# Will this change to a Trainium2 kernel pass its check?

The kernel runs 4 model parts in a row (lintf, samvit, mingru, tinystar) on the 8 cores of one Trainium2 chip. It is written with Tile and Bass and kept as a source tree under src/, which a build step joins into one file. The check builds it, runs it in the instruction-level simulator with the race detector on, and compares the outputs with a reference. The source before the change passes.

## The change

~~~diff
--- a/src/common/consts.py
+++ b/src/common/consts.py
@@ -1,3 +1,5 @@
+from src.common import mm
+from src.common.arena import bank
 from src.common.kit import BF, F32, OP, P
 PLAN = [
     ("const", "ident", [P, P], BF),
@@ -7,11 +9,15 @@
     ("const", "eps5", [P, 1], F32),
     ("const", "eps6", [P, 1], F32),
 ]
+def warm(k, s, n, b, after=(), cols=512):
+    row = k.t["ones"][:, 0:1].broadcast_to([P, cols])
+    mm.chain(s.pe, ((bank(k, b, [P, cols]), k.t["ones"][:], row) for _ in range(n)), after=after)
+    s.holds(k.t["ones"], k.banks[b])
 def make(k, s):
     ident, swap, ones, ones_bd = (k.t[n] for n in ("ident", "swap", "ones", "ones_bd"))
     a = s.pool.memset(ident[:], 0.0)
     a = s.pool.affine_select(ident[:], ident[:], [[-1, P]], OP.not_equal, 1.0, base=0, channel_multiplier=1, after=[a])
-    s.dve.memset(ones[:], 1.0)
+    first = s.dve.memset(ones[:], 1.0)
     s.dve.memset(k.t["eps5"][:], 1e-5)
     s.dve.memset(k.t["eps6"][:], 1e-6)
     b = s.dve.memset(ones_bd[:], 0.0)
@@ -20,4 +26,5 @@
     s.dve.tensor_copy(swap[:, 0:64], ident[:, 64:128], after=[a])
     s.dve.tensor_copy(swap[:, 64:128], ident[:, 0:64])
     s.holds(ident, swap, ones, ones_bd, k.t["eps5"], k.t["eps6"])
+    return first
 
--- a/src/common/norm.py
+++ b/src/common/norm.py
@@ -6,12 +6,15 @@
 def inverse_root(k, s, out, var, scale, eps, after, last=()):
     m = s.act.activation(out, var, ACT.Ln, bias=k.t[eps][:], scale=scale, after=after, last=last)
     return s.act.activation(out, out, ACT.Exp, scale=-0.5, after=[m])
+def reciprocal(k, s, out, in_, eps, after, last=()):
+    m = s.act.activation(out, in_, ACT.Ln, bias=k.t[eps][:] if eps else 0.0, after=after, last=last)
+    return s.act.activation(out, out, ACT.Exp, scale=-1.0, after=[m])
 def affine(s, who, out, in_, g, b, after):
     if who == "act":
         return s.act.activation(out, in_, ACT.Identity, bias=0.0 if b is None else b, scale=g, after=after)
     lane = s.dve if who == "dve" else s.pool
     return lane.tensor_scalar(out, in_, g, b, OP.mult, *([] if b is None else [OP.add]), after=after)
-def feature_norm(k, s, tag, x, xb, h, kts, width, eps, gain, shift, banks, after, share=("dve", "act")):
+def feature_norm(k, s, tag, x, xb, h, kts, width, eps, gain, shift, banks, after, share=("dve", "act", "pool")):
     _, nd, n = x.shape
     sq, t, rstd = k.t[f"{tag}_sq"], k.t[f"{tag}_t"], k.t[f"{tag}_rstd"]
     src, m = x, after[0]
--- a/src/common/section.py
+++ b/src/common/section.py
@@ -26,6 +26,7 @@
         self.done, self.held = {}, []
         self.lanes = [Lane(n, getattr(k, n), k.sems[n], self.done) for n in NAMES]
         self.pe, self.act, self.dve, self.pool = self.lanes
+        self.sp = Lane("sp", k.sp, None, self.done)
     def holds(self, *tensors):
         self.held += [t[:] for t in tensors]
     def close(self):
--- a/src/common/vectors.py
+++ b/src/common/vectors.py
@@ -2,8 +2,8 @@
 from src.common.arena import bank
 from src.common.kit import BF, F32, P
 ROWS = {
-    "lintf": (("lintf_g_a", 4), ("lintf_b_a", 4), ("lintf_b_k", 4), ("lintf_b_v", 4), ("lintf_b_q", 4), ("lintf_b_o", 4),
-              ("lintf_g_m", 4), ("lintf_b_m", 4), ("lintf_b_mup", 16), ("lintf_b_mdown", 4)),
+    "first": (("lintf_g_a", 4), ("lintf_b_a", 4), ("lintf_b_k", 4), ("lintf_b_v", 4)),
+    "lintf": (("lintf_b_q", 4), ("lintf_b_o", 4), ("lintf_g_m", 4), ("lintf_b_m", 4), ("lintf_b_mup", 16), ("lintf_b_mdown", 4)),
     "samvit": (("samvit_g_a", 6), ("samvit_b_a", 6), ("samvit_b_q", 6), ("samvit_b_k", 6), ("samvit_b_v", 6), ("samvit_b_o", 6),
                ("samvit_g_m", 6), ("samvit_b_m", 6), ("samvit_b_up", 12), ("samvit_b_down", 6)),
     "mingru": (("mingru_g_a", 4), ("mingru_b_u", 1), ("mingru_b_f", 1), ("mingru_b_o", 4), ("mingru_g_m", 4)),
--- a/src/lintf/config.py
+++ b/src/lintf/config.py
@@ -3,5 +3,5 @@
 KT = 4
 HT = 16
 EPS = "eps5"
-DEN_EPS = 1e-6
+DEN_EPS = "eps6"
 
--- a/src/lintf/mix.py
+++ b/src/lintf/mix.py
@@ -1,4 +1,4 @@
-from src.common import mm
+from src.common import mm, norm
 from src.common.arena import bank
 from src.common.kit import OP, P
 from src.lintf import plan
@@ -21,9 +21,8 @@
     m = mm.chain(s.pe, [(den, k.t["ones_bd"][:], qk[:].rearrange("p a b -> p (a b)"))], after=[m])
     n = mm.chain(s.pe, ((num[:, i, :], k.t["lin_sbd"][:, i, :], q[:, i, cols]) for i in range(KT)), after=[top, low])
     flat = r[:].rearrange("p a b -> p (a b)")
-    m = s.dve.tensor_scalar_add(flat, den, DEN_EPS, after=[m], last=[k.banks[b["den"]]])
-    m = s.dve.reciprocal(flat, flat, after=[m])
+    m = norm.reciprocal(k, s, flat, den, DEN_EPS, [m], last=[k.banks[b["den"]]])
     m = s.dve.tensor_tensor(mix[:], num, r[:], OP.mult, after=[m, n], last=[k.banks[b["num"]]])
-    s.holds(q, qk, r, k.t["lin_sbd"], k.t["lin_ksum"], k.t["ones_bd"])
+    s.holds(q, qk, r, k.t["lin_sbd"], k.t["lin_ksum"], k.t["ones_bd"], k.t[DEN_EPS])
     return m
 
--- a/src/lintf/norm_in.py
+++ b/src/lintf/norm_in.py
@@ -3,11 +3,13 @@
 from src.common.kit import BF, OP, P
 from src.lintf import plan
 from src.lintf.config import EPS, KT
-def run(k, s):
-    x, st, mv, rs, xn, h = (k.t["lin_" + n] for n in ("x", "st", "mv", "rs", "xn", "h"))
+def stats(k, s):
+    x, st, mv, rs = (k.t["lin_" + n] for n in ("x", "st", "mv", "rs"))
     a = s.dve.bn_stats(st[:], x[:])
     a = s.dve.bn_aggr(mv[:], st[:], after=[a])
-    m = norm.inverse_root(k, s, rs[:], mv[:, 1:2], 1.0, EPS, [a])
+    return norm.inverse_root(k, s, rs[:], mv[:, 1:2], 1.0, EPS, [a])
+def run(k, s, m):
+    x, st, mv, rs, xn, h = (k.t["lin_" + n] for n in ("x", "st", "mv", "rs", "xn", "h"))
     ready = []
     for g in range(2):
         at = slice(g * 256, g * 256 + 256)
@@ -18,7 +20,7 @@
             j = 2 * g + i
             g_, b_ = vectors.column(k, "lintf_g_a", j), vectors.column(k, "lintf_b_a", j)
             ready.append(norm.affine(s, ("dve", "act")[g], h[:, j, :], tp[:, i, :], g_, b_, [b]))
-    s.holds(x, st, mv, rs, xn, h, *(k.banks[b] for b in plan.TP), k.t["ident"], k.t["cols_lintf"], k.t[EPS])
+    s.holds(x, st, mv, rs, xn, h, *(k.banks[b] for b in plan.TP), k.t["ident"], k.t["cols_first"], k.t[EPS])
     assert len(ready) == KT
     return ready
 
--- a/src/lintf/state.py
+++ b/src/lintf/state.py
@@ -28,5 +28,5 @@
         copy(part[0:64, at, 0:64], sp[0:64, :, 0:64], after=[m])
         copy(part[64:128, at, 0:64], sp[64:128, :, 64:128])
         copy(part[:, at, 64:65], sp[:, :, 128:129])
-    s.holds(k.t["lin_h"], kk, v, part, tmp, k.t["vec_lintf"], k.t["ident"], k.slot_of["lin_wk"], *(k.banks[b] for b in (plan.K, plan.V, *plan.STATE)))
+    s.holds(k.t["lin_h"], kk, v, part, tmp, k.t["vec_first"], k.t["ident"], k.slot_of["lin_wk"], *(k.banks[b] for b in (plan.K, plan.V, *plan.STATE)))
 
--- a/src/mingru/stats.py
+++ b/src/mingru/stats.py
@@ -6,8 +6,8 @@
 def fold_gain(k, s):
     w = k.w["min_w3"]
     for kt in range(KT):
-        s.pool.tensor_scalar(w[:, kt], w[:, kt], vectors.column(k, "mingru_g_a", kt), None, OP.mult)
-    s.pool.tensor_scalar(k.t["min_halfb"][:], vectors.column(k, "mingru_b_f"), 1.5, 0.5, OP.add, OP.mult)
+        s.dve.tensor_scalar(w[:, kt], w[:, kt], vectors.column(k, "mingru_g_a", kt), None, OP.mult)
+    s.dve.tensor_scalar(k.t["min_halfb"][:], vectors.column(k, "mingru_b_f"), 1.5, 0.5, OP.add, OP.mult)
     s.holds(k.slot_of["min_w3"], k.t["min_halfb"], k.t["cols_mingru"])
 def roots(k, s):
     y, sq, rs = k.t["sam_y"], k.t["min_ssq"], k.t["min_srs"]
--- a/src/samvit/attention.py
+++ b/src/samvit/attention.py
@@ -1,4 +1,4 @@
-from src.common import mm
+from src.common import mm, norm
 from src.common.arena import bank
 from src.common.kit import ACT, BF, OP, P, X
 from src.samvit import plan
@@ -31,7 +31,7 @@
         md = mm.chain(s.pe, [(den[a : a + 64], k.t["ones"][:, a : a + 64], pt[:, :, a : a + 64])], after=flat)
     for a in (0, 64):
         m = mm.chain(s.pe, ((out[a : a + 64, i, :], v[:, 128 * i + a : 128 * i + a + 64], pt[:, i, a : a + 64]) for i in range(KT)))
-    md = s.dve.reciprocal(rinv[:], den, after=[md], last=[k.banks[plan.DEN]])
+    md = norm.reciprocal(k, s, rinv[:], den, None, [md], last=[k.banks[plan.DEN]])
     m = s.dve.tensor_tensor(mix[:], out, rinv[:], OP.mult, after=[m, md], last=[k.banks[plan.MIX]])
     s.holds(*(k.t["sam_" + n] for n in ("q", "k", "v", "pb", "mx", "p", "pt", "rinv", "rev")), k.t["ident"], k.t["ones"])
     return m
--- a/src/samvit/bias.py
+++ b/src/samvit/bias.py
@@ -1,8 +1,8 @@
 from concourse.bass import AP
 from src.common.kit import OP, P
-def load(k, queue):
+def load(k, queue, pid):
     pb, table = k.t["sam_pb"], k.ins["samvit_pos_bias"][:, :].tensor
-    odd = k.pid % 2
+    odd = pid % 2
     for a in range(2):
         for other in range(2):
             at = a * 1023 + (512 - odd * 128 if other else 448)
--- a/src/schedule.py
+++ b/src/schedule.py
@@ -30,30 +30,38 @@
         k = Kit(tc, ins, outs)
         es.enter_context(arena.placed(k, PLANS, SLOTS))
         k.gathers = outputs.gathers(k)
-        k.pid = k.nc.partition_id()
         es.enter_context(exchange.opened(k, k.gathers))
         es.enter_context(tc.manual_schedule())
         stream = Stream(k)
-        loads = iter([*lin_loads.loads(ins), *sam_loads.loads(ins), *min_loads.loads(ins), *tin_loads.loads(ins)])
+        loads = [*lin_loads.loads(ins), *sam_loads.loads(ins), *min_loads.loads(ins), *tin_loads.loads(ins)]
+        loads.insert(16, tin_loads.past(ins, "k"))
+        loads.insert(22, tin_loads.past(ins, "v"))
+        loads = iter(loads)
         take = lambda n: stream.run(next(loads) for _ in range(n))
         setup.first(k)
+        take(3)
+        vectors.load(k, "samvit", k.sp)
+        take(7)
+        vectors.load(k, "mingru", k.sp)
+        vectors.load(k, "tinystar", k.sp)
         take(6)
         setup.zeros(k)
-        setup.later(k)
-        take(10)
         lintf(k, take)
         samvit(k, take)
         mingru(k, take)
         tinystar(k, take)
 def lintf(k, take):
     with section(k, "lin_in") as s:
-        state.run(k, s, norm_in.run(k, s))
-    take(1)
+        stats = norm_in.stats(k, s)
+        vectors.columns(k, s, "first", 7)
+        state.run(k, s, norm_in.run(k, s, stats))
     exchange.all_gather(k, "state", k.t["lin_parts"][:], k.t["lin_part"][:].rearrange("p a b -> p (a b)"), "R p c -> S p R c")
     with section(k, "lin_q") as s:
         query.run(k, s)
-    with section(k, "sam_cols") as s:
-        vectors.columns(k, s, "samvit", 7)
+        consts.warm(k, s, 8, 1)
+    for name, b in (("lintf", 2), ("samvit", 3)):
+        with section(k, f"cols_{name}") as s:
+            vectors.columns(k, s, name, b)
     with section(k, "lin_state") as s:
         marks = mix.state(k, s)
         xf, ready = lin_second.attend(k, s, 1, mix.mixed(k, s, 1, *marks))
@@ -85,11 +93,9 @@
     exchange.pair_swap(k, "hidden_in", [(k.t["sam_hh"][:, 1], k.t["sam_hh"][:, 0])])
     lintf_first_half(k, 1)
     outputs.send(k, "y0", 0)
-    take(4)
+    take(2)
     with section(k, "sam_mlp") as s:
         sam_second.mlp(k, s)
-    take(4)
-    outputs.store(k, "y0")
     exchange.pair_swap(k, "sums", [(k.t["sam_recv"][:], k.t["sam_send"][:])])
     tables.use(k, "ln_exp")
     with section(k, "min_cols") as s:
@@ -98,7 +104,6 @@
         stats.fold_gain(k, s)
     with section(k, "sam_finish") as s:
         sam_second.finish(k, s)
-    take(1)
 def mingru(k, take):
     flat = "p a b -> p (a b)"
     exchange.all_gather(k, "x", k.t["min_x"][:], k.t["sam_y"][:, 0:4, :].rearrange(flat), "R p c -> S p R c")
@@ -114,15 +119,19 @@
     outputs.send(k, "y1")
     with section(k, "min_gates") as s:
         gates.run(k, s)
+    take(3)
+    outputs.store(k, "y0")
     tables.use(k, "ln_exp")
     exchange.all_to_all(k, "z", k.t["min_z"][:], k.t["min_zs"][:].rearrange(flat), "R p (S c) -> S p R c")
     with section(k, "min_own") as s:
         own.run(k, s)
     with section(k, "tin_turn") as s:
         tin_keys.turn(k, s, range(6))
+    with section(k, "min_second") as s:
+        marks = min_second.attend(k, s)
+        min_second.mlp(k, s, *marks)
+    take(5)
     outputs.store(k, "y1")
-    with section(k, "min_second") as s:
-        min_second.mlp(k, s, *min_second.attend(k, s))
     tables.use(k, "ln_exp")
 def tinystar(k, take):
     flat = "p a b -> p (a b)"
--- a/src/setup.py
+++ b/src/setup.py
@@ -4,28 +4,24 @@
 from src.samvit import bias as sam_bias
 from src.tinystar import keys as tin_keys
 def first(k):
-    x = k.t["lin_x"]
+    for name in vectors.ROWS:
+        k.dve.memset(k.t[f"vec_{name}"][:], 0.0)
+    vectors.load(k, "first", k.sp)
+    pid, x = k.act.partition_id(), k.t["lin_x"]
     for half in range(2):
-        k.sp.dma_start(out=x[half * 64 : half * 64 + 64, :], in_=k.ins["lintf_x"][ds(k.pid * 64 + half * 512, 64), :])
-    with section(k, "consts") as s:
-        consts.make(k, s)
-    k.pool.memset(k.t["vec_lintf"][:], 0.0)
+        k.act.dma_start(out=x[half * 64 : half * 64 + 64, :], in_=k.ins["lintf_x"][ds(pid * 64 + half * 512, 64), :])
     vectors.load(k, "lintf", k.act)
     tables.use(k, "ln_exp")
-    k.pool.memset(k.t["lin_v"][:, :, 128:129], 1.0)
-    with section(k, "lin_cols") as s:
-        vectors.columns(k, s, "lintf", 7)
-    k.pool.memset(k.t["lin_sbd"][:], 0.0)
+    with section(k, "consts") as s:
+        consts.warm(k, s, 16, 0, [consts.make(k, s)])
+    k.dve.memset(k.t["lin_v"][:, :, 128:129], 1.0)
+    k.dve.memset(k.t["lin_sbd"][:], 0.0)
+    sam_bias.load(k, k.act, pid)
 def zeros(k):
-    for name in ("vec_samvit", "vec_mingru", "vec_tinystar", "sam_q"):
-        k.pool.memset(k.t[name][:], 0.0)
+    k.pool.memset(k.t["sam_q"][:], 0.0)
     with section(k, "reversal") as s:
         sam_bias.reversal(k, s)
     with section(k, "masks") as s:
         tin_keys.masks(k, s)
-def later(k):
-    vectors.load(k, "samvit", k.sp)
-    sam_bias.load(k, k.sp)
-    vectors.load(k, "mingru", k.sp)
-    vectors.load(k, "tinystar", k.sp)
+    k.pid = k.pool.partition_id()
 
--- a/src/tinystar/attention.py
+++ b/src/tinystar/attention.py
@@ -1,4 +1,4 @@
-from src.common import mm
+from src.common import mm, norm
 from src.common.arena import bank
 from src.common.kit import ACT, BF, OP, P, X
 from src.tinystar import plan
@@ -52,7 +52,7 @@
     mms += [(out[:, c * 24 : c * 24 + 24], tail[:, c, :], p[:, 5, c * 24 : c * 24 + 24], [ready[5]]) for c in range(PAIRS)]
     md = mm.chain(s.pe, ((den, k.t["ones"][:, 0:64], p[:, j, :], [ready[j]]) for j in range(7)))
     m = mm.chain(s.pe, mms + [(out, vn[:], p[:, 6, :], [new_value])])
-    md = s.dve.reciprocal(rinv[:], den, after=[md], last=[k.banks[plan.DEN]])
+    md = norm.reciprocal(k, s, rinv[:], den, None, [md], last=[k.banks[plan.DEN]])
     cut = lambda t, u: t[:, :].rearrange("p (b t u) -> p u t b", u=2, t=KT)[:, u]
     odd = s.dve.tensor_tensor(low[:], cut(out, 1), cut(rinv, 1), OP.mult, after=[m, md])
     even = s.dve.tensor_tensor(mix[0:64], cut(out, 0), cut(rinv, 0), OP.mult, last=[k.banks[plan.MIX]])
--- a/src/tinystar/loads.py
+++ b/src/tinystar/loads.py
@@ -3,10 +3,10 @@
     main = whole(past[:, 0, 0:640, :].rearrange("b (p j) e -> p b (j e)", j=5), 12, 320)
     tail = past[:, 0, 640:704, :].rearrange("(c a) p e -> a p c e", a=2)
     return main, ([(lambda v, a=a: v[a * 64 : a * 64 + 64], tail[a]) for a in range(2)], (6, 64))
+def past(ins, c):
+    main, tail = cache(ins[f"tinystar_{c}_past"])
+    return [(f"tin_{c}", main), (f"tin_{c}_tail", tail)]
 def loads(ins):
-    for c in "kv":
-        main, tail = cache(ins[f"tinystar_{c}_past"])
-        yield [(f"tin_{c}", main), (f"tin_{c}_tail", tail)]
     yield [("tin_wq", cols(ins["tinystar_w_q"]))]
     yield [("tin_wk", cols(ins["tinystar_w_k"])), ("tin_wv", cols(ins["tinystar_w_v"]))]
     yield [("tin_wo", cols(ins["tinystar_w_o"]))]
~~~

## Review

The change moves loads, adds warm-up matmuls, and moves k.pid; schedule.py is the file that the change edits most. What is the order of the first sections, exchanges and loads before the change?

~~~text
$ cat -n src/schedule.py | sed -n '1,80p'
1	from contextlib import ExitStack
2	from src import outputs, setup
3	from src.common import arena, consts, exchange, rows, tables, vectors
4	from src.common.kit import Kit
5	from src.common.section import section
6	from src.common.stream import Stream
7	from src.lintf import loads as lin_loads
8	from src.lintf import mix, norm_in, query, state
9	from src.lintf import plan as lin_plan
10	from src.lintf import second as lin_second
11	from src.mingru import gates, own, stats
12	from src.mingru import loads as min_loads
13	from src.mingru import plan as min_plan
14	from src.mingru import second as min_second
15	from src.samvit import attention as sam_attention
16	from src.samvit import loads as sam_loads
17	from src.samvit import plan as sam_plan
18	from src.samvit import project_in
19	from src.samvit import second as sam_second
20	from src.tinystar import attention as tin_attention
21	from src.tinystar import keys as tin_keys
22	from src.tinystar import loads as tin_loads
23	from src.tinystar import plan as tin_plan
24	from src.tinystar import queries
25	from src.tinystar import second as tin_second
26	SLOTS = 16
27	PLANS = (consts.PLAN, vectors.PLAN, lin_plan.TENSORS, sam_plan.TENSORS, min_plan.TENSORS, tin_plan.TENSORS)
28	def run(tc, ins, outs):
29	    with ExitStack() as es:
30	        k = Kit(tc, ins, outs)
31	        es.enter_context(arena.placed(k, PLANS, SLOTS))
32	        k.gathers = outputs.gathers(k)
33	        k.pid = k.nc.partition_id()
34	        es.enter_context(exchange.opened(k, k.gathers))
35	        es.enter_context(tc.manual_schedule())
36	        stream = Stream(k)
37	        loads = iter([*lin_loads.loads(ins), *sam_loads.loads(ins), *min_loads.loads(ins), *tin_loads.loads(ins)])
38	        take = lambda n: stream.run(next(loads) for _ in range(n))
39	        setup.first(k)
40	        take(6)
41	        setup.zeros(k)
42	        setup.later(k)
43	        take(10)
44	        lintf(k, take)
45	        samvit(k, take)
46	        mingru(k, take)
47	        tinystar(k, take)
48	def lintf(k, take):
49	    with section(k, "lin_in") as s:
50	        state.run(k, s, norm_in.run(k, s))
51	    take(1)
52	    exchange.all_gather(k, "state", k.t["lin_parts"][:], k.t["lin_part"][:].rearrange("p a b -> p (a b)"), "R p c -> S p R c")
53	    with section(k, "lin_q") as s:
54	        query.run(k, s)
55	    with section(k, "sam_cols") as s:
56	        vectors.columns(k, s, "samvit", 7)
57	    with section(k, "lin_state") as s:
58	        marks = mix.state(k, s)
59	        xf, ready = lin_second.attend(k, s, 1, mix.mixed(k, s, 1, *marks))
60	        tables.use(k, "gelu")
61	        lin_second.mlp(k, s, 1, xf, ready)
62	    tables.use(k, "ln_exp")
63	def lintf_first_half(k, part, marks=None):
64	    if part == 0:
65	        with section(k, "lin_attend0") as s:
66	            return lin_second.attend(k, s, 0, mix.mixed(k, s, 0, None, None, None))
67	    with section(k, "lin_mlp0") as s:
68	        m = lin_second.mlp(k, s, 0, None, [None] * 4)
69	        rows.to_rows(k, s, k.t["lin_y0"], k.t["lin_rows0"][:], lin_plan.REST[0]["rows"], [m])
70	        s.holds(k.t["lin_rows0"], k.t["ident"])
71	def samvit(k, take):
72	    with section(k, "sam_kv") as s:
73	        project_in.keys_values(k, s)
74	    exchange.pair_swap(k, "kv", [(k.t["sam_k"][:, 1], k.t["sam_k"][:, 0]), (k.t["sam_v"][64:128, :], k.t["sam_v"][0:64, :])])
75	    with section(k, "sam_q") as s:
76	        project_in.queries(k, s)
77	        rows.to_rows(k, s, k.t["lin_y1"], k.t["lin_rows1"][:], lin_plan.REST[1]["rows"])
78	        s.holds(k.t["lin_rows1"], k.t["lin_y1"])
79	    outputs.send(k, "y0", 1)
80	    lintf_first_half(k, 0)
~~~

arena.py is the place that likely puts tensors, banks and slots. What are the placement code and the slot size?

~~~text
$ grep -rnE '^' src/common/arena.py
1:from contextlib import contextmanager
2:from src.common.kit import BF, F32, P
3:PRIVATE = ("const", "recv", "keys")
4:SHARED = ("even", "odd")
5:SLOT = 4608
6:def size_of(shape, dtype):
7:    n = 4 if dtype == F32 else 2
8:    for s in shape[1:]:
9:        n *= s
10:    return (n + 31) // 32 * 32
11:def layout(plans, slots):
12:    end = {r: 0 for r in PRIVATE + SHARED}
13:    spots = {}
14:    for plan in plans:
15:        at = {r: end[r] if r in PRIVATE else 0 for r in end}
16:        for region, name, shape, dtype, *over in plan:
17:            assert name not in spots, name
18:            if over:
19:                spots[name] = spots[over[0]]
20:                continue
21:            spots[name] = (region, at[region])
22:            at[region] += size_of(shape, dtype)
23:        for r in end:
24:            end[r] = max(end[r], at[r])
25:    base, total = {}, slots * SLOT * 2
26:    for r in PRIVATE + SHARED:
27:        base[r], total = total, total + end[r]
28:    return {name: base[region] + at for name, (region, at) in spots.items()}, total
29:@contextmanager
30:def placed(k, plans, slots):
31:    nc = k.nc
32:    spots, total = layout(plans, slots)
33:    with nc.sbuf_tensor("arena", [P, total // 2], BF) as arena:
34:        base = nc.lookup_mloc(arena).addr
35:        for plan in plans:
36:            for _, name, shape, dtype, *_ in plan:
37:                k.t[name] = nc.alloc_sbuf_tensor_at(name, list(shape), dtype, offset=base + spots[name])
38:        k.slots = [nc.alloc_sbuf_tensor_at(f"slot{i}", [P, SLOT], BF, offset=base + i * SLOT * 2) for i in range(slots)]
39:        k.banks = [nc.alloc_psum_tensor(f"bank{i}", [P, 512], F32) for i in range(8)]
40:        yield
(51 lines in all)
~~~

The placement code was shown: slots lie first, then five regions, with even and odd reset for each plan. Moving k.pid to setup.zeros may leave earlier users without it; where is pid used?

~~~text
$ grep -rnE 'pid|partition_id' src
src/samvit/bias.py:5:    odd = k.pid % 2
src/schedule.py:33:        k.pid = k.nc.partition_id()
src/common/rank0.py:22:                k.cc.remote_dma(dst, src, remote_sem=k.cc_sem[name], pid=to.peer_pid, routing_id=to.peer_routing_id, dma_engine_mask=to.peer_dma_mask)
src/common/exchange.py:34:            k.cc.remote_dma(dst, src, remote_sem=k.cc_sem[name], pid=peer.peer_pid, routing_id=peer.peer_routing_id, dma_engine_mask=peer.peer_dma_mask)
src/setup.py:9:        k.sp.dma_start(out=x[half * 64 : half * 64 + 64, :], in_=k.ins["lintf_x"][ds(k.pid * 64 + half * 512, 64), :])
src/mingru/own.py:6:    s.pool.tensor_copy(own[:, :, 0:FIRST], xt[:, :, ds(k.pid * FIRST, FIRST)], after=[m])
src/mingru/own.py:7:    s.pool.tensor_copy(own[:, :, FIRST:N], xt[:, :, ds(k.pid * LAST + (T - 8 * LAST), LAST)])
~~~

Moving store y0 beyond send y1 could mix semaphores between them. How does rank0.py count and wait for each send and store?

~~~text
$ grep -rnE '^' src/common/rank0.py
1:from concourse import mybir
2:from concourse.libnrt import ArmIdentity
3:from concourse.replica_groups import get_cc_xor_peer_info
4:from src.common.plan import CORES
5:POOL, SP = mybir.EngineType.Pool, mybir.EngineType.SP
6:def peer(arm):
7:    return get_cc_xor_peer_info(arm.logical, arm.logical % CORES)
8:def increments(sends):
9:    arms = [ArmIdentity(i, n=128) for i in range(128)]
10:    chips = {}
11:    for arm in arms:
12:        if arm.logical % CORES:
13:            chips[arm.logical // CORES] = chips.get(arm.logical // CORES, 0) + peer(arm).peer_dma_mask.bit_count()
14:    assert len(set(chips.values())) == 1, chips
15:    return sends * chips.popitem()[1]
16:def send(k, name, pieces):
17:    for arm in k.tc.SwitchCoreId([POOL], n=128):
18:        rank = arm.logical % CORES
19:        if rank:
20:            to = peer(arm)
21:            for dst, src in pieces(rank):
22:                k.cc.remote_dma(dst, src, remote_sem=k.cc_sem[name], pid=to.peer_pid, routing_id=to.peer_routing_id, dma_engine_mask=to.peer_dma_mask)
23:def store(k, name, gather, sends, own, others):
24:    for arm in k.tc.SwitchCoreId([POOL, SP], n=128):
25:        if arm.logical % CORES == 0:
26:            k.cc.wait_inc(k.cc_sem[name], increments(sends), acquire=[gather[:, :]])
27:            for dst, src in (*own, *others):
28:                k.sp.dma_start(out=dst, in_=src)
~~~

outputs.py calls rank0 and has the parts for y0 to y3. What does a store read?

~~~text
$ grep -rnE '^' src/outputs.py
1:from src.common import rank0
2:from src.common.kit import BF
3:from src.mingru.config import FIRST, LAST
4:SHAPES = {"y0": (1024, 512), "y1": (512, 768), "y2": (320, 512), "y3": (96, 768)}
5:def gathers(k):
6:    return {name: k.nc.dram_tensor(f"{name}_all", list(shape), BF) for name, shape in SHAPES.items()}
7:def parts(k, name):
8:    if name == "y0":
9:        return [(lambda r, h=h: h * 512 + r * 64, k.t[f"lin_rows{h}"][:]) for h in (0, 1)]
10:    if name == "y1":
11:        return [(lambda r: r * 64, k.t["sam_rows"][:])]
12:    if name == "y2":
13:        rows = k.t["min_rows"]
14:        return [(lambda r: r * FIRST, rows[0:FIRST]), (lambda r: 8 * FIRST + r * LAST, rows[FIRST:])]
15:    return [(lambda r: r * 12, k.t["tin_rows"][:])]
16:def send(k, name, which=None):
17:    gather = k.gathers[name]
18:    chosen = parts(k, name) if which is None else [parts(k, name)[which]]
19:    rank0.send(k, name, lambda r: [(gather[at(r) : at(r) + rows.shape[0], :], rows) for at, rows in chosen])
20:def store(k, name):
21:    out, gather, own, others = k.outs[int(name[1])], k.gathers[name], [], []
22:    for at, rows in parts(k, name):
23:        n = rows.shape[0]
24:        own.append((out[at(0) : at(0) + n, :], rows))
25:        others.append((out[at(1) : at(8), :], gather[at(1) : at(8), :]))
26:    rank0.store(k, name, gather, len(own), own, others)
~~~

The lin_in section now also holds a bank 7 transpose, and lin_q a warm-up on bank 1. What are the bank numbers and tensor regions of the lintf plan?

~~~text
$ grep -rnE '^' src/lintf/plan.py
1:from src.common.kit import BF, F32, P
2:TENSORS = [
3:    ("even", "lin_x", [P, 512], BF),
4:    ("even", "lin_st", [P, 6], F32),
5:    ("even", "lin_mv", [P, 2], F32),
6:    ("even", "lin_rs", [P, 1], F32),
7:    ("even", "lin_xn", [P, 512], BF),
8:    ("even", "lin_h", [P, 4, P], BF),
9:    ("even", "lin_min", [P, 512], F32),
10:    ("even", "lin_k", [P, 512], BF),
11:    ("even", "lin_v", [P, 4, 129], BF),
12:    ("even", "lin_part", [P, 4, 65], BF),
13:    ("recv", "lin_parts", [P, 8, 260], BF),
14:    ("even", "lin_q", [P, 4, P], BF),
15:    ("even", "lin_sbd", [P, 4, P], BF),
16:    ("even", "lin_ksum", [P, 4, 1], F32),
17:    ("even", "lin_qk", [P, 4, 64], BF),
18:    ("even", "lin_r", [P, 4, 64], F32, "lin_xn"),
19:    ("even", "lin_mix", [P, 4, 64], BF),
20:    ("even", "lin_x2", [P, 4, 64], F32),
21:    ("even", "lin_x2b", [P, 4, 64], BF),
22:    ("even", "lin_sq", [P, 4, 64], BF),
23:    ("even", "lin_c", [P, 4, 64], F32),
24:    ("even", "lin_t", [P, 4, 64], F32, "lin_v"),
25:    ("even", "lin_rstd", [P, 64], F32),
26:    ("even", "lin_hn", [P, 4, 64], BF),
27:    ("even", "lin_hid", [P, 16, 64], BF, "lin_min"),
28:    ("even", "lin_y0", [P, 4, 64], BF),
29:    ("even", "lin_y1", [P, 4, 64], BF),
30:    ("even", "lin_rows0", [64, 512], BF, "lin_k"),
31:    ("even", "lin_rows1", [64, 512], BF, "lin_h"),
32:]
33:TP, K, V, STATE, Q, TOTAL = (0, 1), 2, 3, (4, 5), 6, 7
34:REST = {1: dict(den=0, num=1, out=2, norm=(3, 4), up=(5, 6), down=7, rows=0), 0: dict(den=0, num=1, out=2, norm=(3, 0), up=(1, 2), down=3, rows=0)}
~~~

The lintf plan put lin_rows0 on lin_k and lin_rows1 on lin_h in region even; store y0, now after min_gates, reads both. Which mingru tensors lie in even, at which offsets?

~~~text
$ grep -rnE '^' src/mingru/plan.py
1:from src.common.kit import BF, F32, P
2:TENSORS = [
3:    ("recv", "min_x", [P, 8, 256], BF),
4:    ("recv", "min_r", [P, 8, 64], F32),
5:    ("recv", "min_z", [P, 8, 40], BF),
6:    ("odd", "min_ssq", [P, 4, 64], BF),
7:    ("odd", "min_srs", [P, 64], F32),
8:    ("even", "min_xt", [P, 4, 320], BF),
9:    ("even", "min_own", [P, 4, 40], BF),
10:    ("const", "min_halfb", [P, 1], F32),
11:    ("even", "min_f", [P, 320], F32),
12:    ("even", "min_u", [P, 320], F32),
13:    ("even", "min_s", [P, 320], F32),
14:    ("even", "min_keep", [P, 320], F32),
15:    ("even", "min_shut", [P, 320], F32),
16:    ("even", "min_trail", [P, 320], F32),
17:    ("even", "min_zs", [P, 8, 40], BF),
18:    ("even", "min_x2", [P, 4, 40], F32),
19:    ("even", "min_x2b", [P, 4, 40], BF),
20:    ("even", "min_sq", [P, 4, 40], BF),
21:    ("even", "min_t", [P, 4, 40], F32),
22:    ("even", "min_rstd", [P, 40], F32),
23:    ("even", "min_h", [P, 4, 40], BF),
24:    ("even", "min_act", [P, 12, 40], F32, "min_f"),
25:    ("even", "min_hid", [P, 12, 40], BF, "min_keep"),
26:    ("even", "min_y", [P, 4, 40], BF),
27:    ("even", "min_rows", [40, 512], BF),
28:]
29:STATS = 3
30:F, U, Y = 4, 5, 6
31:OUT, NORM = 7, (None, 0)
32:GATE, UP, DOWN, ROWS = 1, 2, 3, 4
~~~

The lintf plan keeps its work tensors in even. Which tensors does gates.py write before the moved store y0, as the mingru tensors there decide the overlap?

~~~text
$ grep -rnE '^' src/mingru/gates.py
1:from src.common import mm, vectors
2:from src.common.arena import bank
3:from src.common.kit import ACT, OP, P
4:from src.mingru import plan
5:from src.mingru.config import FIRST, FROM, KT, LAST, T
6:def project(k, s):
7:    x, w = k.t["min_x"], k.w["min_w3"]
8:    marks = []
9:    for b, i in ((plan.F, 2), (plan.U, 1), (plan.Y, 0)):
10:        out = bank(k, b, [P, T])
11:        marks.append(mm.chain(s.pe, ((out, w[:, kt, i, :], x[:, 0:FROM, kt * 64 : kt * 64 + 64]) for kt in range(KT))))
12:    s.holds(x, k.slot_of["min_w3"])
13:    return marks
14:def run(k, s):
15:    f, u, sd, keep, shut, trail, zs = (k.t["min_" + n] for n in ("f", "u", "s", "keep", "shut", "trail", "zs"))
16:    mf, mu, my = project(k, s)
17:    r = k.t["min_r"][:, 0:FROM, :].rearrange("p r c -> p (r c)")
18:    full = lambda b: bank(k, b, [P, T])
19:    m = s.dve.tensor_tensor(f[:], full(plan.F), r, OP.mult, after=[mf], last=[k.banks[plan.F]])
20:    m = s.act.activation(f[:], f[:], ACT.Tanh, bias=k.t["min_halfb"][:], scale=0.5, after=[m])
21:    ms = s.pool.tensor_scalar(shut[:], f[:], -0.5, 0.5, OP.mult, OP.add, after=[m])
22:    mu = s.dve.tensor_tensor(u[:], full(plan.U), r, OP.mult, after=[mu], last=[k.banks[plan.U]])
23:    my = s.dve.tensor_tensor(sd[:], full(plan.Y), r, OP.mult, after=[my], last=[k.banks[plan.Y]])
24:    mk = s.dve.tensor_scalar(keep[:], f[:], 0.5, 0.5, OP.mult, OP.add, after=[m])
25:    my = s.act.activation(sd[:], sd[:], ACT.Silu, after=[my])
26:    mu = s.dve.scalar_tensor_tensor(u[:], u[:], vectors.column(k, "mingru_b_u"), shut[:], OP.add, OP.mult, after=[mu, ms])
27:    m = s.dve.tensor_tensor_scan(trail[:], keep[:], u[:], 0.0, OP.mult, OP.add, after=[mk, mu])
28:    s.dve.wait(m, my)
29:    for lo, n, a in ((0, FIRST, 0), (8 * FIRST, LAST, FIRST)):
30:        cut = lambda t: t[:, lo : lo + 8 * n].rearrange("p (s c) -> p s c", s=8)
31:        s.dve.tensor_tensor(zs[:, :, a : a + n], cut(trail), cut(sd), OP.mult)
32:    s.holds(f, u, sd, keep, shut, trail, zs, k.t["min_r"], k.t["min_halfb"], k.t["cols_mingru"])
~~~

The even offsets sum to lin_rows1 at 2144 to 3168 and lin_rows0 at 5216 to 6240; min_f is 2880 to 4160, min_u 4160 to 5440, min_s 5440 to 6720, which dve writes before the moved store. The overlap of lin_rows0 and lin_rows1 with the mingru tensors stands on printed plans. The docs are asked: what do they say a read of bytes owned by another tensor does?

~~~text
$ grep -rnE 'uninit|stale|unwritten|overlap|no longer|overwritten|another tensor' docs
(library or docs, not printed)
~~~

The docs grep pointed to docs/trainium-docs/programming-models/02-tile.md line 154, on aliases at shared bytes. What does it say of ordering aliased reads after writes?

~~~text
$ cat -n docs/trainium-docs/programming-models/02-tile.md | sed -n '140,185p'
(library or docs, not printed)
~~~

Docs line 154 is on how accesses to aliases are ordered around a section with done=, and line 184 on the order of issue under manual_schedule. Does the simulator track which tensor last owned bytes that are read?

~~~text
$ grep -rnE '(never|not) written|overlap-kill|last writer|owner of|written through|wrote .* tensor|uninitiali|another (tensor|memory)|different tensor|clobber|evicted' lib/concourse
(library or docs, not printed)
~~~

The grep pointed to lib/concourse/bass_interp_rust.pyi lines 461 to 465: reads of bytes last written through another tensor raise by default. The overlap of lin_rows0 and lin_rows1 with min_f, min_u and min_s stays. Does the check raise on the store y0 read?

## Verdict

1. The change moves outputs.store "y0" from before the "sums" exchange to after min_gates. Its own part reads lin_rows0 and lin_rows1 on rank 0 (outputs.py lines 8-9, 24; rank0.py lines 25-28).
2. Region even restarts at 0 for each plan (arena.py line 15). lin_rows1 lies on lin_h, 1024+32+32+32+1024 = 2144 to 3168; lin_rows0 on lin_k, 2144+1024+2048 = 5216 to 6240. In mingru, min_f is 2560+320 = 2880 to 4160, min_u to 5440, min_s to 6720.
3. Before, the store preceded every line of gates.py. Now gates.py lines 19, 22 and 23 write these tiles first. In program order the store follows the overwrite. bass_interp_rust.pyi lines 461 and 462 say that such a read raises while check_uninitialized_reads is on, which is its default. This hazard weighs most and should fire as a bad read.
4. Banks: in lin_in, bank 7 is outside TP, K, V, STATE. Warm bank 1 is not Q (6). This hazard is closed.
5. k.pid's later user is pool in own.py, and bias gets act's pid. This hazard is closed.

Forecast: bad read.

## The check

~~~text
tile_stack_lintf_samvit_mingru_tinystar.py: 48 modules, 1361 lines
E   concourse.bass_interp.WorkerFailure: Worker process crashed during simulation: 1 (exit code 1)
E   Worker 1 raised RuntimeError: Attempt to read data for sbuf tensor timed_kernel/lin_rows0_137 (id: 50) accessed memory that's potentially conflicting with
E     - timed_kernel/min_u_176 (debug: Some(OpDebugInfo(OpDebugInfoData { op_name: None, tensorizer_id: None, filename: Some("tile_stack_lintf_samvit_mingru_tinystar.py"), lineno: Some(97), bass_funcname: Some("common_arena__placed"), kernel_name: Some("test_tile_stack_lintf_samvit_mingru_tinystar:timed_kernel"), 
E     - timed_kernel/min_s_177 (debug: Some(OpDebugInfo(OpDebugInfoData { op_name: None, tensorizer_id: None, filename: Some("tile_stack_lintf_samvit_mingru_tinystar.py"), lineno: Some(97), bass_funcname: Some("common_arena__placed"), kernel_name: Some("test_tile_stack_lintf_samvit_mingru_tinystar:timed_kernel"), 
E    [len(self.mem_ids) = 154]
E   caused by RuntimeError: in instruction I-2597: OpDebugInfo(OpDebugInfoData { op_name: None, tensorizer_id: None, filename: Some("tile_stack_lintf_samvit_mingru_tinystar.py"), lineno: Some(207), bass_funcname: Some("common_rank0__store"), kernel_name: Some("test_tile_stack_lintf_samvit_mingru_tinystar:timed_kernel"), 
1 failed
~~~

## Finding the cause

The check raised on worker 1: lin_rows0 read in rank0.store met min_u and min_s bytes, as forecast. For store y1: in which regions do tin_kt, tin_tt and tin_q lie?

~~~text
$ grep -rnE '^' src/tinystar/plan.py
1:from src.common.kit import BF, F32, P
2:TENSORS = [
3:    ("keys", "tin_kt", [P, 6, 5, P], BF),
4:    ("keys", "tin_tt", [P, 6, P], BF),
5:    ("keys", "tin_masks", [P, 2, 144], BF),
6:    ("keys", "tin_q", [P, 6, 2, 12], BF),
7:    ("keys", "tin_kn", [P, P], BF),
8:    ("keys", "tin_vn", [P, 64], BF),
9:    ("odd", "tin_a_sq", [P, 4, 12], BF),
10:    ("odd", "tin_a_c", [P, 4, 12], F32),
11:    ("odd", "tin_a_t", [P, 4, 12], F32),
12:    ("odd", "tin_a_rstd", [P, 12], F32),
13:    ("odd", "tin_h", [P, 6, 12], BF),
14:    ("odd", "tin_qs", [P, 6, 12], BF),
15:    ("odd", "tin_m1", [P, 144], F32),
16:    ("odd", "tin_m2", [P, 144], F32),
17:    ("odd", "tin_m3", [P, 144], BF),
18:    ("odd", "tin_m", [72, 2], F32),
19:    ("odd", "tin_d", [72, 2, 72], BF),
20:    ("odd", "tin_p", [P, 7, 144], BF),
21:    ("odd", "tin_rinv", [64, 144], F32),
22:    ("odd", "tin_mix", [P, 6, 12], BF),
23:    ("odd", "tin_up", [64, 6, 12], BF),
24:    ("odd", "tin_x2", [P, 6, 12], F32),
25:    ("odd", "tin_x2b", [P, 6, 12], BF),
26:    ("odd", "tin_sq", [P, 6, 12], BF),
27:    ("odd", "tin_c", [P, 6, 12], F32),
28:    ("odd", "tin_t", [P, 6, 12], F32),
29:    ("odd", "tin_rstd", [P, 12], F32),
30:    ("odd", "tin_hn", [P, 6, 12], BF),
31:    ("recv", "tin_hh", [P, 8, 72], BF),
32:    ("odd", "tin_hid", [P, 3, 96], BF),
33:    ("odd", "tin_part", [P, 8, 72], BF),
34:    ("recv", "tin_parts", [P, 8, 72], BF),
35:    ("odd", "tin_y", [P, 6, 12], BF),
36:    ("odd", "tin_rows", [12, 768], BF),
37:]
38:TURN = (0, 1)
39:NORM_A = (0, 1)
40:Q, SWAP, KN, VN = 2, 3, 4, 0
(44 lines in all)
~~~

Which tensors does min_second write before the delayed store y1, as they could lie on sam_rows?

~~~text
$ grep -rnE '^' src/mingru/second.py
1:from src.common import mm, norm, project, tables
2:from src.common.arena import bank
3:from src.common.kit import ACT, OP, P
4:from src.mingru import plan
5:from src.mingru.config import CT, EPS, HT, KT, N, WIDTH
6:def attend(k, s):
7:    z, own, x2, x2b = (k.t["min_" + n] for n in ("z", "own", "x2", "x2b"))
8:    residual = lambda m: (k.t["ident"][:], own[:, m, :])
9:    w = lambda kt, m: k.w["min_wo"][:, kt, m * P : (m + 1) * P]
10:    out, m = project.project(k, s, plan.OUT, w, lambda kt: z[:, kt, :], CT, KT, N, "mingru_b_o", residual)
11:    xb, xf = project.split_sum(k, s, "min", out, plan.OUT, [m])
12:    ready = norm.feature_norm(k, s, "min", x2[:], x2b[:], k.t["min_h"], range(KT), WIDTH, EPS, "mingru_g_m", None, plan.NORM, (xf, xb))
13:    tables.use(k, "silu")
14:    s.holds(z, own, x2, x2b, *(k.t["min_" + n] for n in ("sq", "t", "rstd", "h")), k.slot_of["min_wo"])
15:    s.holds(*(k.t[n] for n in ("ident", "ones", EPS, "vec_mingru", "cols_mingru")))
16:    return xf, ready
17:def mlp(k, s, xf, ready):
18:    h, act, hid, x2, y = (k.t["min_" + n] for n in ("h", "act", "hid", "x2", "y"))
19:    outs, marks = [bank(k, b, [P, HT, N]) for b in (plan.GATE, plan.UP)], []
20:    for out, name in zip(outs, ("gate", "up")):
21:        w = mm.column_blocks([k.w[f"min_{name}{i}"] for i in range(3)], KT)
22:        marks.append(mm.chain(s.pe, mm.features(lambda m: out[:, m, :], w, lambda kt: h[:, kt, :], range(KT), range(HT), lambda kt: [ready[kt]])))
23:    m = s.act.activation(act[:], outs[0], ACT.Silu, after=[marks[0]], last=[k.banks[plan.GATE]])
24:    m = s.dve.tensor_tensor(hid[:], outs[1], act[:], OP.mult, after=[marks[1], m], last=[k.banks[plan.UP]])
25:    out = bank(k, plan.DOWN, [P, KT, N])
26:    w = mm.row_blocks([k.w["min_down0"], k.w["min_down1"]], 8)
27:    m = mm.chain(s.pe, mm.features(lambda m: out[:, m, :], w, lambda kt: hid[:, kt, :], range(HT), range(KT)), after=[m])
28:    m = s.dve.tensor_tensor(y[:], out, x2[:], OP.add, after=[m, xf], last=[k.banks[plan.DOWN]])
29:    s.holds(h, act, hid, x2, y, *(k.slot_of[f"min_{n}"] for n in ("gate0", "gate1", "gate2", "down0", "down1")))
30:    return m
~~~

The moved store y0 is the line to place again. What are the exact lines of schedule.py around min_gates in the changed file?

~~~text
$ cat -n src/schedule.py | sed -n '94,140p'
94	    lintf_first_half(k, 1)
95	    outputs.send(k, "y0", 0)
96	    take(2)
97	    with section(k, "sam_mlp") as s:
98	        sam_second.mlp(k, s)
99	    exchange.pair_swap(k, "sums", [(k.t["sam_recv"][:], k.t["sam_send"][:])])
100	    tables.use(k, "ln_exp")
101	    with section(k, "min_cols") as s:
102	        vectors.columns(k, s, "mingru", 0)
103	    with section(k, "min_gain") as s:
104	        stats.fold_gain(k, s)
105	    with section(k, "sam_finish") as s:
106	        sam_second.finish(k, s)
107	def mingru(k, take):
108	    flat = "p a b -> p (a b)"
109	    exchange.all_gather(k, "x", k.t["min_x"][:], k.t["sam_y"][:, 0:4, :].rearrange(flat), "R p c -> S p R c")
110	    with section(k, "min_roots") as s:
111	        stats.roots(k, s)
112	    tables.use(k, "silu")
113	    exchange.all_gather(k, "roots", k.t["min_r"][:], k.t["min_srs"][:], "R p c -> S p R c")
114	    with section(k, "sam_rows") as s:
115	        rows.to_rows(k, s, k.t["sam_y"], k.t["sam_rows"][:], sam_plan.ROWS)
116	        s.holds(k.t["sam_y"], k.t["sam_rows"], k.t["ident"])
117	    with section(k, "tin_cols") as s:
118	        vectors.columns(k, s, "tinystar", 1)
119	    outputs.send(k, "y1")
120	    with section(k, "min_gates") as s:
121	        gates.run(k, s)
122	    take(3)
123	    outputs.store(k, "y0")
124	    tables.use(k, "ln_exp")
125	    exchange.all_to_all(k, "z", k.t["min_z"][:], k.t["min_zs"][:].rearrange(flat), "R p (S c) -> S p R c")
126	    with section(k, "min_own") as s:
127	        own.run(k, s)
128	    with section(k, "tin_turn") as s:
129	        tin_keys.turn(k, s, range(6))
130	    with section(k, "min_second") as s:
131	        marks = min_second.attend(k, s)
132	        min_second.mlp(k, s, *marks)
133	    take(5)
134	    outputs.store(k, "y1")
135	    tables.use(k, "ln_exp")
136	def tinystar(k, take):
137	    flat = "p a b -> p (a b)"
138	    with section(k, "tin_attention") as s:
139	        ready = queries.normed(k, s)
140	        q = queries.spread_heads(k, s, ready)
~~~

tin_kt, tin_tt and tin_q lie in keys, and schedule.py lines 120 to 123 show the moved store behind min_gates. The min tensors named in second.py lie in even or recv, so sam_rows in odd is apart from them. Does the store ahead of min_gates, with take(3) before it, pass the check?

The message names lin_rows0, read in rank0.store on worker 1, with bytes last written through min_u and min_s. lin_rows0 sits on lin_k at even offset 5216 to 6240 (src/lintf/plan.py line 30); min_u is at 4160 to 5440 and min_s at 5440 to 6720 (src/mingru/plan.py lines 12 and 13), because arena.py line 15 restarts even for each plan. gates.py lines 22 and 23 write both in section min_gates. The change moved outputs.store "y0" behind that section, to schedule.py line 123, so rank 0 copies its own rows only after the overwrite, and lin_rows1 on lin_h likewise meets min_f. A wait at the store cannot restore the bytes; with the tensors placed so, this try puts the store ahead of min_gates.

~~~diff
--- a/src/schedule.py
+++ b/src/schedule.py
@@ -117,10 +117,10 @@
     with section(k, "tin_cols") as s:
         vectors.columns(k, s, "tinystar", 1)
     outputs.send(k, "y1")
+    take(3)
+    outputs.store(k, "y0")
     with section(k, "min_gates") as s:
         gates.run(k, s)
-    take(3)
-    outputs.store(k, "y0")
     tables.use(k, "ln_exp")
     exchange.all_to_all(k, "z", k.t["min_z"][:], k.t["min_zs"][:].rearrange(flat), "R p (S c) -> S p R c")
     with section(k, "min_own") as s:
~~~

The kernel should pass: store y0 reads lin_rows0 and lin_rows1 before min_f, min_u and min_s are written, and the three loads still go ahead of it on k.sp. Store y1 likely stays safe, since sam_rows lies in odd. The logarithm form of the reciprocals is likely accurate enough.

~~~text
tile_stack_lintf_samvit_mingru_tinystar.py: 48 modules, 1361 lines
Relative error of output 0 in the simulator: 2.576e-03
Relative error of output 1 in the simulator: 3.557e-03
Relative error of output 2 in the simulator: 4.623e-03
Relative error of output 3 in the simulator: 5.171e-03
1 passed
~~~

The fix was run again with one part left out at a time (lines of the changed kernel):
- src/schedule.py:120: needed; without it: E   KeyError: 'min_gate2'
- src/schedule.py:122: needed; without it: E   StopIteration

## Why

The change moves outputs.store "y0" behind section min_gates in src/schedule.py. On rank 0 that store copies lin_rows0 and lin_rows1. In region even, lin_rows0 takes lin_k's bytes, 5216 to 6240; min_u covers 4160 to 5440 and min_s 5440 to 6720, and gates.py lines 22 and 23 write both. The failed run names lin_rows0, min_u and min_s in rank0.store; that lin_rows1 meets min_f follows from the plans and was not shown by a run. The patched kernel, with take(3) and the store ahead of min_gates, passed. The patch moved both together, and the runs with one part left out ended in KeyError and StopIteration, so they do not isolate the store's place. In these runs, store y0 failed behind the min_gates writes over lin_rows0 and held ahead of them.

Read before the verdict: src/schedule.py:1-80, docs/trainium-docs/programming-models/02-tile.md:140-185.
